# Will this change to a Trainium2 kernel pass its check?

The kernel runs 3 model parts in a row (whispe, codegen350, persimmon) on the 8 cores of one Trainium2 chip. It is written with Tile and Bass and kept as a source tree under src/, which a build step joins into one file. The check builds it, runs it in the instruction-level simulator with the race detector on, and compares the outputs with a reference. The source before the change passes.

## The change

~~~diff
--- a/src/persimmon/down.py
+++ b/src/persimmon/down.py
@@ -1,15 +1,16 @@
 from src.common.finish import send_partial
 from src.persimmon.config import FIRST_COLUMN, TILES
 BANKS = (4, 6, 0, 2)
-def run(k):
+TURNS = [(j, half) for half in range(2) for j in range(TILES)]
+def run(k, turns):
     jobs = []
-    for turn in range(2 * TILES):
-        j, half = divmod(turn, 2)
+    for turn in turns:
+        j, half = TURNS[turn]
         cols = slice(1024 * half, 1024 * (half + 1))
         pairs = [(k["p.hid"][:, m, :], k[f"p.wdn{m // 2}"][:, m % 2, cols]) for m in range(8)]
         jobs.append((BANKS[turn], pairs, j, k.take(f"p.part{turn}")))
     k.pipeline.run("p_down", [k["p.hid"], *(k[f"p.wdn{i}"] for i in range(4))], jobs)
-    for turn in range(2 * TILES):
+    for turn in turns:
         at = FIRST_COLUMN + 1024 * turn
         send_partial(k, k["e.got"][:, at : at + 1024], k[f"p.part{turn}"][:])
 
--- a/src/persimmon/finish.py
+++ b/src/persimmon/finish.py
@@ -4,13 +4,12 @@
 from src.persimmon.config import FIRST, FIRST_COLUMN, ROWS, TILES
 def load(k, group):
     row(k, "p.bdn", k.ins["persimmon_b_down"], group)
-def run(k):
-    y = k.take("p.y")
-    for half in range(2):
-        cols, pair = slice(1024 * half, 1024 * (half + 1)), k.banks.pair("p_sum", 4 + 2 * half)
-        parts = [(FIRST + i, partial(k, "e.got", FIRST_COLUMN + 2048 * i + 1024 * half, 1024)) for i in range(TILES)]
-        reduce_rows(k, pair, parts, ROWS, "p.bdn", (k["c.y"],), cols.start)
-        copy_rows(k, y[:, cols], pair, ROWS)
-        collect(k, k[f"e.p{half}"], y[ROWS, cols])
-        store(k, k[f"e.p{half}"], k.outs[2][:, cols], 0, TILES)
+def run(k, half):
+    y = k.live.get("p.y") or k.take("p.y")
+    cols, pair = slice(1024 * half, 1024 * (half + 1)), k.banks.pair("p_sum", 4 + 2 * half)
+    parts = [(FIRST + i, partial(k, "e.got", FIRST_COLUMN + 1024 * (TILES * half + i), 1024)) for i in range(TILES)]
+    reduce_rows(k, pair, parts, ROWS, "p.bdn", (k["c.y"],), cols.start)
+    copy_rows(k, y[:, cols], pair, ROWS)
+    collect(k, k[f"e.p{half}"], y[ROWS, cols])
+    store(k, k[f"e.p{half}"], k.outs[2][:, cols], 0, TILES)
 
--- a/src/persimmon/plan.py
+++ b/src/persimmon/plan.py
@@ -14,7 +14,7 @@
     Buffer("p.relu", (128, 2, 256), F32, "p.up", "p.up"),
     Buffer("p.hid", (128, 8, 256), BF16, "p.up", "p.down"),
     *(Buffer(f"p.part{i}", (128, 1024), BF16, "p.down", "p.finish") for i in range(4)),
-    Buffer("p.y", (64, 2048), BF16, "p.finish", "p.finish"),
+    Buffer("p.y", (64, 2048), BF16, "p.down", "p.finish"),
 ]
 def _up(i):
     half, first = i // 2, 4 * (i % 2)
--- a/src/schedule.py
+++ b/src/schedule.py
@@ -64,6 +64,7 @@
     w_attend.run(k)
     k.consts.selectors()
     c_rotary.tables(k)
+    p_norm.widen(k)
     w_out.prepare(k)
     fold = p_fold.Fold(k, 6)
     fold.step(4)
@@ -77,12 +78,11 @@
     w_out.measure(k, w.TRAIL)
     w_up.start(k, w.LEAD, "e.h0", 2, 2).run()
     k.take("p.scaled")
-    p_norm.widen(k)
-    fold_weights(k, range(2))
     w_out.send(k, w.TRAIL, 2, "e.h1", "w.hl1")
     w_out.keep(k, w.TRAIL)
     k.stream.run_behind(p_plan.DOWN_LOADS[:2], k["w.arrived0"])
     w_down.run(k, LEAD, (0, 2, 4, 0))
+    fold_weights(k, range(2))
     for j in LEAD:
         w_down.send(k, j)
     trail = w_up.start(k, w.TRAIL, "e.h1", 2, 4)
@@ -106,6 +106,7 @@
     for j in TRAIL:
         w_down.send(k, j, k["c.arrived"])
     w_hand.to_rank0(k, w.LEAD)
+    w_hand.to_output(k, w.LEAD, LEAD)
     lead, trail = c_up.start(k, c.LEAD, 0), c_up.start(k, c.TRAIL, 2)
     lead.step(4)
     c_qkv.turns(k, 3, lambda: lead.step(10))
@@ -138,10 +139,11 @@
     c_hand.total(k, c.TRAIL, C_TRAIL, 6)
     c_hand.store(k, c.TRAIL)
     c_hand.to_rank0(k, c.TRAIL)
-    w_hand.to_output(k, w.LEAD, LEAD, k["p.arrived"])
     w_hand.to_output(k, w.TRAIL, TRAIL, k["p.arrived"])
     c_hand.to_output(k, c.LEAD, C_LEAD, k["p.arrived"])
     c_hand.to_output(k, c.TRAIL, C_TRAIL)
-    p_down.run(k)
-    p_finish.run(k)
+    p_down.run(k, range(3))
+    p_finish.run(k, 0)
+    p_down.run(k, range(3, 4))
+    p_finish.run(k, 1)
 
~~~

## Review

The change reorders the persimmon down turns, splits finish into halves, moves widen and fold_weights and moves a w_hand.to_output call. What order do the stages have in src/schedule.py before the change?

~~~text
$ cat -n src/schedule.py | sed -n '1,80p'
1	from src.codegen350 import attend as c_attend
2	from src.codegen350 import config as c
3	from src.codegen350 import down as c_down
4	from src.codegen350 import ffn_up as c_up
5	from src.codegen350 import hand_over as c_hand
6	from src.codegen350 import norm_in as c_norm
7	from src.codegen350 import plan as c_plan
8	from src.codegen350 import qkv as c_qkv
9	from src.codegen350 import rotary as c_rotary
10	from src.common import landing
11	from src.common.norms import EXP_SET
12	from src.common.transpose import warm
13	from src.persimmon import down as p_down
14	from src.persimmon import ffn_up as p_up
15	from src.persimmon import finish as p_finish
16	from src.persimmon import fold as p_fold
17	from src.persimmon import norm_in as p_norm
18	from src.persimmon import plan as p_plan
19	from src.whispe import attend as w_attend
20	from src.whispe import config as w
21	from src.whispe import ffn_down as w_down
22	from src.whispe import ffn_up as w_up
23	from src.whispe import hand_over as w_hand
24	from src.whispe import norm_in as w_norm
25	from src.whispe import out_proj as w_out
26	from src.whispe import plan as w_plan
27	from src.whispe import qkv as w_qkv
28	STAGES = (
29	    "start", "w.norm", "w.qkv", "w.attend", "w.out", "w.up", "w.down", "w.hand", "c.norm", "w.late", "c.qkv", 
30	    "c.attend", "c.up", "c.down", "w.last", "c.hand", "p.norm", "c.late", "p.up", "p.down", "p.finish", "end",
31	)
32	LEAD, TRAIL = range(4), range(4, 6)
33	C_LEAD, C_TRAIL = range(2, 4), range(2)
34	def shards():
35	    return {**w_plan.SHARDS, **c_plan.SHARDS, **p_plan.SHARDS}
36	def buffers(tables):
37	    weights = [*w_plan.WEIGHTS, *c_plan.WEIGHTS, *p_plan.WEIGHTS]
38	    return [*tables, *landing.BUFFERS, *weights, *w_plan.WORK, *c_plan.WORK, *p_plan.WORK]
39	def load(k):
40	    group = []
41	    w_norm.load(k)
42	    for one in (w_qkv.load, w_out.load, w_hand.load, c_norm.load, c_hand.load, p_finish.load):
43	        one(k, group)
44	    k.nc.scalar.preload_act_table_set(EXP_SET)
45	    k.stream.run(w_plan.LOADS[:3])
46	    k.stream.small(k.nc.sync, group)
47	    k.stream.run(w_plan.LOADS[3:] + c_plan.LOADS)
48	    for one in (w_up.load, c_up.load, p_up.load):
49	        one(k)
50	    w_attend.prepare(k)
51	    k.take_rows("w.xl", w.MINE)
52	    k.consts.late()
53	def fold_weights(k, blocks):
54	    for fb in blocks:
55	        p_fold.weights(k, fb)
56	def nothing():
57	    pass
58	def run(k):
59	    w_norm.run(k, w_qkv.Projections(k).step)
60	    k.stream.run(p_plan.UP_LOADS)
61	    k.local_rows(k["w.xl"], k.ins["whispe_x"], w.TILES)
62	    c_rotary.load(k)
63	    p_norm.load(k)
64	    w_attend.run(k)
65	    k.consts.selectors()
66	    c_rotary.tables(k)
67	    w_out.prepare(k)
68	    fold = p_fold.Fold(k, 6)
69	    fold.step(4)
70	    w_out.project(k, w.LEAD, 2)
71	    fold.step(10)
72	    w_out.measure(k, w.LEAD)
73	    w_out.send(k, w.LEAD, 4, "e.h0", "w.hl0")
74	    w_out.keep(k, w.LEAD)
75	    w_out.project(k, w.TRAIL, 0)
76	    fold.step(10)
77	    w_out.measure(k, w.TRAIL)
78	    w_up.start(k, w.LEAD, "e.h0", 2, 2).run()
79	    k.take("p.scaled")
80	    p_norm.widen(k)
~~~

The diff alone shows only fragments of the schedule. What stands in the second part of src/schedule.py, where the output and down calls are moved?

~~~text
$ cat -n src/schedule.py | sed -n '80,150p'
80	    p_norm.widen(k)
81	    fold_weights(k, range(2))
82	    w_out.send(k, w.TRAIL, 2, "e.h1", "w.hl1")
83	    w_out.keep(k, w.TRAIL)
84	    k.stream.run_behind(p_plan.DOWN_LOADS[:2], k["w.arrived0"])
85	    w_down.run(k, LEAD, (0, 2, 4, 0))
86	    for j in LEAD:
87	        w_down.send(k, j)
88	    trail = w_up.start(k, w.TRAIL, "e.h1", 2, 4)
89	    trail.step(32)
90	    fold_weights(k, range(2, 6))
91	    trail.store()
92	    k.nc.scalar.preload_act_table_set(EXP_SET)
93	    k.take_rows("w.y", w.MINE)
94	    w_hand.total(k, w.LEAD, LEAD, 0)
95	    c_norm.norm(k)
96	    w_down.run(k, TRAIL, (2, 4))
97	    c_norm.send(k, 2)
98	    fold_weights(k, range(6, 8))
99	    w_hand.store(k, w.LEAD)
100	    c_attend.prepare(k)
101	    k.take_rows("c.y", c.MINE.stop)
102	    fold.step(8)
103	    warm(k, 5, 14)
104	    c_qkv.project(k, 3)
105	    k.stream.run_behind(p_plan.DOWN_LOADS[2:], k["c.arrived"])
106	    for j in TRAIL:
107	        w_down.send(k, j, k["c.arrived"])
108	    w_hand.to_rank0(k, w.LEAD)
109	    lead, trail = c_up.start(k, c.LEAD, 0), c_up.start(k, c.TRAIL, 2)
110	    lead.step(4)
111	    c_qkv.turns(k, 3, lambda: lead.step(10))
112	    c_qkv.values(k, 5)
113	    fold.turn(5)
114	    c_attend.maxima(k, 1, lambda: lead.step(4))
115	    lead.step(32)
116	    c_attend.weights(k, 1, lambda: trail.step(6))
117	    c_attend.values(k, 1)
118	    trail.step(32)
119	    lead.store()
120	    trail.store()
121	    k.nc.scalar.preload_act_table_set(EXP_SET)
122	    c_attend.maxima(k, 0, nothing)
123	    c_down.run(k, 2, 0)
124	    c_attend.weights(k, 0, nothing)
125	    c_down.run(k, 3, 2)
126	    c_attend.values(k, 0)
127	    w_hand.total(k, w.TRAIL, TRAIL, 0)
128	    w_hand.store(k, w.TRAIL)
129	    c_down.run(k, 0, 4)
130	    w_hand.to_rank0(k, w.TRAIL)
131	    c_hand.total(k, c.LEAD, C_LEAD, 0)
132	    p_norm.norm(k)
133	    c_down.run(k, 1, 2)
134	    p_norm.send(k, 4)
135	    c_hand.store(k, c.LEAD)
136	    c_hand.to_rank0(k, c.LEAD)
137	    p_up.run(k)
138	    c_hand.total(k, c.TRAIL, C_TRAIL, 6)
139	    c_hand.store(k, c.TRAIL)
140	    c_hand.to_rank0(k, c.TRAIL)
141	    w_hand.to_output(k, w.LEAD, LEAD, k["p.arrived"])
142	    w_hand.to_output(k, w.TRAIL, TRAIL, k["p.arrived"])
143	    c_hand.to_output(k, c.LEAD, C_LEAD, k["p.arrived"])
144	    c_hand.to_output(k, c.TRAIL, C_TRAIL)
145	    p_down.run(k)
146	    p_finish.run(k)
~~~

src/schedule.py lines 64 to 80 put widen after w_up and k.take("p.scaled"); lines 141 to 146 hold the outputs and the down and finish calls. What does widen read and write?

~~~text
$ cat -n src/persimmon/norm_in.py | sed -n '1,17p'
1	from src.common.landing import hidden
2	from src.common.norms import RowNorm
3	from src.common.transpose import BLOCKS, turn_rows
4	from src.common.types import BF16, F32, PARTS
5	from src.persimmon.config import ROWS
6	def load(k):
7	    for x in ("g", "b"):
8	        t = k.live[f"p.{x}m"] = k.small.tile([PARTS, 2, BLOCKS], BF16, name=f"p_{x}m", bufs=1)
9	        k.nc.sync.dma_start(out=t[:], in_=k.ins[f"persimmon_{x}_m"].rearrange("(h p k) -> p h k", h=2, k=BLOCKS))
10	    k.live["p.gm32"] = k.small.tile([PARTS, 2, BLOCKS], F32, name="p_gm32", bufs=1)
11	def widen(k):
12	    k.nc.scalar.copy(out=k["p.gm32"][:], in_=k["p.gm"][:])
13	def norm(k):
14	    RowNorm(k, k[f"c.total{ROWS.start}"], ROWS).write(k.take("p.z"))
15	def send(k, bank):
16	    own, to = k.take("p.zl"), hidden(k, "e.h1", 32)
17	    turn_rows(k, "p_turn", bank, own, k["p.z"], ROWS, lambda half: k.exchange.gather_blocks(to, own[:], half))
~~~

Lines 11 and 12 show widen copying p.gm to p.gm32 on the scalar engine, with both tiles made in load at lines 6 to 10. What do fold.py's Fold and weights read, write and take?

~~~text
$ cat -n src/persimmon/fold.py | sed -n '1,37p'
1	from src.common.types import ACT, ALU, F32, PARTS
2	BLOCKS, HALVES = 8, 2
3	def block(k, half, fb):
4	    return k[f"p.wup{2 * half + fb // 4}"][:, fb % 4, :]
5	class Fold:
6	    def __init__(self, k, bank):
7	        self.k, self.row = k, k.banks.pair("p_row", bank)
8	        self.products = self._products()
9	    def _products(self):
10	        k, last = self.k, HALVES * BLOCKS - 1
11	        for i in range(last + 1):
12	            half, fb = divmod(i, BLOCKS)
13	            for n, ps in enumerate(self.row):
14	                k.nc.tensor.matmul(
15	                    ps[:1, 0, :], lhsT=k["p.bm"][:, half, fb : fb + 1], rhs=block(k, half, fb)[:, 512 * n : 512 * (n + 1)],
16	                    start=i == 0, stop=i == last,
17	                )
18	                yield
19	    def step(self, count):
20	        for _ in range(count):
21	            next(self.products, None)
22	    def turn(self, bank):
23	        k, nc, row = self.k, self.k.nc, self.k.take("p.row")
24	        for n, ps in enumerate(self.row):
25	            nc.scalar.copy(out=row[:, 512 * n : 512 * (n + 1)], in_=ps[:1, 0, :])
26	        ps = k.banks.f32("p_column", bank)
27	        for m in range(BLOCKS):
28	            nc.tensor.matmul(
29	                ps[:, 0, m : m + 1], lhsT=row[:, PARTS * m : PARTS * (m + 1)], rhs=k.consts.one[:], start=True, stop=True
30	            )
31	        k.live["p.bias"] = k.small.tile([PARTS, BLOCKS], F32, name="p_bias", bufs=1)
32	        nc.vector.tensor_tensor(out=k["p.bias"][:], in0=ps[:, 0, :BLOCKS], in1=k["p.bup"][:], op=ALU.add)
33	def weights(k, fb):
34	    one, two, part = block(k, 0, fb), block(k, 1, fb), k["p.scaled"]
35	    gains = [k["p.gm32"][:, half, fb : fb + 1] for half in range(HALVES)]
36	    k.nc.scalar.activation(out=part[:, fb % 2, :], in_=two, func=ACT.Copy, scale=gains[1])
37	    k.nc.vector.scalar_tensor_tensor(out=one, in0=one, scalar=gains[0], in1=part[:, fb % 2, :], op0=ALU.mult, op1=ALU.add)
~~~

fold.py lines 33 to 37 write p.scaled and overwrite the half 0 blocks, which the 24 matmuls stepped at lines 69, 71 and 76 of src/schedule.py include (16 of half 0). What lifetimes does src/persimmon/plan.py give to p.y and the neighbouring buffers?

~~~text
$ cat -n src/persimmon/plan.py | sed -n '1,28p'
1	from src.common.arena import Buffer
2	from src.common.stream import Load, whole
3	from src.common.types import AXES, BF16, F32
4	SHARDS = {"persimmon_w_up": (None, AXES), "persimmon_b_up": (AXES,), "persimmon_w_down": (AXES, None)}
5	WEIGHTS = [
6	    *(Buffer(f"p.wup{i}", (128, 4, 1024), BF16, "w.qkv", "p.up") for i in range(4)),
7	    *(Buffer(f"p.wdn{i}", (128, 2, 2048), BF16, ("w.up", "c.qkv")[i // 2], "p.down") for i in range(4)),
8	]
9	WORK = [
10	    Buffer("p.z", (64, 1024), BF16, "p.norm", "p.norm"),
11	    Buffer("p.zl", (128, 8, 32), BF16, "p.norm", "p.up"),
12	    Buffer("p.row", (1, 1024), F32, "c.qkv", "c.qkv"),
13	    Buffer("p.scaled", (128, 2, 1024), BF16, "w.up", "c.norm"),
14	    Buffer("p.relu", (128, 2, 256), F32, "p.up", "p.up"),
15	    Buffer("p.hid", (128, 8, 256), BF16, "p.up", "p.down"),
16	    *(Buffer(f"p.part{i}", (128, 1024), BF16, "p.down", "p.finish") for i in range(4)),
17	    Buffer("p.y", (64, 2048), BF16, "p.finish", "p.finish"),
18	]
19	def _up(i):
20	    half, first = i // 2, 4 * (i % 2)
21	    def source(ins):
22	        rows = ins["persimmon_w_up"].rearrange("(h p k) n -> h p k n", h=2, k=8)
23	        return rows[half][:, first : first + 4, :]
24	    return Load(f"p.wup{i}", whole, source)
25	def _down(i):
26	    return Load(f"p.wdn{i}", whole, lambda ins: ins["persimmon_w_down"].rearrange("(m p) n -> p m n", p=128)[:, 2 * i : 2 * i + 2, :])
27	UP_LOADS = [_up(i) for i in range(4)]
28	DOWN_LOADS = [_down(i) for i in range(4)]
~~~

plan.py line 17 gives p.y the stage p.finish. How does the arena place buffers and take them?

~~~text
$ cat -n src/common/arena.py | sed -n '1,42p'
1	from dataclasses import dataclass
2	from concourse import mybir
3	ALIGN = 64
4	LIMIT = 190 * 1024
5	@dataclass(frozen=True)
6	class Buffer:
7	    name: str
8	    shape: tuple
9	    dtype: object
10	    born: str
11	    dies: str
12	    @property
13	    def size(self):
14	        n = 4 if self.dtype == mybir.dt.float32 else 2
15	        for d in self.shape[1:]:
16	            n *= d
17	        return -(-n // ALIGN) * ALIGN
18	def pack(buffers, stages):
19	    at = {s: i for i, s in enumerate(stages)}
20	    placed, where = [], {}
21	    for b in buffers:
22	        lo, hi = at[b.born], at[b.dies]
23	        assert lo <= hi, f"{b.name} dies before it is born"
24	        busy = sorted((o, o + s) for o, s, l, h in placed if l <= hi and lo <= h)
25	        spot = 0
26	        for start, end in busy:
27	            if start - spot >= b.size:
28	                break
29	            spot = max(spot, end)
30	        assert spot + b.size <= LIMIT, f"{b.name}: no room at {spot} for {b.size} bytes"
31	        assert b.name not in where, f"{b.name} is listed twice"
32	        placed.append((spot, b.size, lo, hi))
33	        where[b.name] = spot
34	    return where
35	class Arena:
36	    def __init__(self, pool, buffers, stages):
37	        self.pool = pool
38	        self.buffers = {b.name: b for b in buffers}
39	        self.where = pack(buffers, stages)
40	    def take(self, name):
41	        b = self.buffers[name]
42	        return self.pool.tile(list(b.shape), b.dtype, offset=self.where[name], name=name.replace(".", "_"))
~~~

The printed files show first-fit placement by stage (arena.py lines 18 to 34). How does src/common/pipeline.py treat a second run with the same name?

~~~text
$ cat -n src/common/pipeline.py | sed -n '1,33p'
1	from src.common.types import PARTS
2	RING = 3
3	class Pipeline:
4	    def __init__(self, kit):
5	        self.kit, self.count = kit, 0
6	        names = ("full", "dve", "act")
7	        self.sets = [[kit.tc.alloc_semaphore(f"pipe{i}_{x}") for x in names] for i in range(RING)]
8	    def run(self, name, operands, jobs):
9	        k, nc = self.kit, self.kit.nc
10	        full, dve, act = self.sets[self.count % RING]
11	        self.count += 1
12	        done, pairs_at, last_use = {(full, 2 * len(jobs)): operands}, {}, {}
13	        with k.tc.tile_critical(name=name, done=done):
14	            for turn, (bank, pairs, j, out) in enumerate(jobs):
15	                pair = pairs_at.get(bank) or k.banks.pair(name, bank)
16	                pairs_at[bank] = pair
17	                done[(dve, turn + 1)], done[(act, turn + 1)] = [pair[0], out], [pair[1], out]
18	                for n, ps in enumerate(pair):
19	                    if bank in last_use:
20	                        nc.tensor.wait_ge((dve, act)[n], last_use[bank])
21	                    self.fill(ps[:, 0, :], pairs, j, n).then_inc(full, 1)
22	                nc.vector.wait_ge(full, 2 * turn + 1)
23	                nc.vector.tensor_copy(out=out[:, :512], in_=pair[0][:, 0, :]).then_inc(dve, 1)
24	                nc.scalar.wait_ge(full, 2 * turn + 2)
25	                nc.scalar.copy(out=out[:, 512:], in_=pair[1][:, 0, :]).then_inc(act, 1)
26	                last_use[bank] = turn + 1
27	    def fill(self, ps, pairs, j, n):
28	        for i, (left, right) in enumerate(pairs):
29	            mm = self.kit.nc.tensor.matmul(
30	                ps, lhsT=left[:, PARTS * j : PARTS * (j + 1)], rhs=right[:, 512 * n : 512 * (n + 1)],
31	                start=i == 0, stop=i == len(pairs) - 1,
32	            )
33	        return mm
~~~

pipeline.py lines 7 to 12 rotate three semaphore sets and count from zero in each run, with no clear printed in the file. Where do the docs explain done and clears in a critical section?

~~~text
$ grep -rnE 'done=|tile_critical|critical section' docs
(library or docs, not printed)
~~~

The docs grep pointed to programming-models/02-tile.md lines 118 to 160; it says the values in done count from the section's entry, which lets sections share a semaphore. How is a section ordered with done?

~~~text
$ cat -n docs/trainium-docs/programming-models/02-tile.md | sed -n '118,172p'
(library or docs, not printed)
~~~

Line 157 says that Tile counts a semaphore listed in done until the context closes, raises the values of the body's own wait_ge by what that semaphore had already counted when the section began, and holds an increment back until the count of the previous section is complete. Pipeline.run lists all three semaphores of its set. What does to_output of w_hand touch?

~~~text
$ cat -n src/whispe/hand_over.py | sed -n '1,16p'
1	from src.common.finish import collect, copy_rows, reduce_rows
2	from src.common.finish import store as store_rows
3	from src.common.landing import partial
4	from src.common.params import row
5	def load(k, group):
6	    row(k, "w.bdn", k.ins["whispe_b_down"], group)
7	def total(k, rows, tiles, bank):
8	    k.live[f"w.total{rows.start}"] = pair = k.banks.pair("w_sum", bank)
9	    parts = [(j, partial(k, "e.got", 1024 * j, 1024)) for j in tiles]
10	    reduce_rows(k, pair, parts, rows, "w.bdn", (k["w.hi"], k["w.lo"]))
11	def store(k, rows):
12	    copy_rows(k, k["w.y"], k[f"w.total{rows.start}"], rows)
13	def to_rank0(k, rows):
14	    collect(k, k[f"e.w{rows.start}"], k["w.y"][rows, :])
15	def to_output(k, rows, tiles, after=None):
16	    store_rows(k, k[f"e.w{rows.start}"], k.outs[0], tiles.start, len(tiles), after)
~~~

The hand_over lines show that to_output reads box e.w of its rows. What values do TILES, FIRST, FIRST_COLUMN and ROWS have in src/persimmon/config.py?

~~~text
$ cat -n src/persimmon/config.py | sed -n '1,7p'
1	TOKENS = 256
2	TILES = TOKENS // 128
3	FIRST = 2
4	WIDTH = 2048
5	HIDDEN = 1024
6	FIRST_COLUMN = 2048
7	ROWS = slice(32, 64)
~~~

The config lines give landing columns 2048 on for persimmon, shared with whispe tiles 4 and 5. How does codegen350's hand_over.py read e.got and give k's c.total, on which the persimmon norm depends?

~~~text
$ cat -n src/codegen350/hand_over.py | sed -n '1,15p'
1	from src.common.finish import collect, copy_rows, reduce_rows
2	from src.common.finish import store as store_rows
3	from src.common.landing import partial
4	from src.common.params import row
5	def load(k, group):
6	    row(k, "c.bdn", k.ins["codegen350_b_down"], group)
7	def total(k, rows, tiles, bank):
8	    k.live[f"c.total{rows.start}"] = pair = k.banks.pair("c_sum", bank)
9	    reduce_rows(k, pair, [(j, partial(k, "e.got", 1024 * j, 1024)) for j in tiles], rows, "c.bdn", (k["w.y"],))
10	def store(k, rows):
11	    copy_rows(k, k["c.y"], k[f"c.total{rows.start}"], rows)
12	def to_rank0(k, rows):
13	    collect(k, k[f"e.c{rows.start}"], k["c.y"][rows, :])
14	def to_output(k, rows, tiles, after=None):
15	    store_rows(k, k[f"e.c{rows.start}"], k.outs[1], tiles.start, len(tiles), after)
~~~

The landing columns from 2048 on are shared with codegen350 tiles 2 and 3 as well; c_hand.total reads w.y, so w_hand.total of TRAIL precedes the persimmon norm. The exact new offset of p.y was not computed. Does the check accept the changed kernel?

## Verdict

1. The down turns become half-major, finish splits by half, p.y is born in p.down, and widen, two weight folds and one output store move.
2. Columns: turn 2*half+j goes to 2048+1024*turn, and finish reads 2048+1024*(2*half+i). They match.
3. Landing reuse across cores: turns 0 and 1 overlap codegen350 tiles 2 and 3, turns 2 and 3 whispe tiles 4 and 5. The reads of the codegen350 tiles feed c.total32 directly, those of the whispe tiles through w.y; the persimmon norm and its gather need c.total32 before p_down, as before.
4. Semaphores: the added pipeline run reuses one of the three sets; 02-tile.md lines 147 and 157 count from the section's entry and hold increments.
5. Deadlock: the e.p0 gather stands ahead of turn 3, but of the four down turns it needs only 0 and 1.
6. Folding: 24 products cover half 0 before folding overwrites it; the later ones read half 1. Widen still follows the load of p.gm.
7. Memory weighs most: p.y needs 4096 bytes apart from everything live in p.down. pack gives disjoint bytes to buffers whose stages overlap; room is likely, though the exact offset was not computed and stays open.

Forecast: passes.

## The check

~~~text
tile_stack_whispe_codegen350_persimmon.py: 43 modules, 1315 lines
Relative error of output 0 in the simulator: 3.464e-03
Relative error of output 1 in the simulator: 4.918e-03
Relative error of output 2 in the simulator: 5.756e-03
1 passed
~~~

## What the pass rests on

The check passed with relative errors up to 5.756e-03, which leaves the choice of guard open; the stage that gives birth to p.y is the lead candidate. What do the docs say of two pool tiles placed by offset on shared bytes while the older one is still used later?

~~~text
$ grep -rnE offset= docs/trainium-docs/programming-models/02-tile.md
(library or docs, not printed)
~~~

The docs grep pointed to 02-tile.md lines 48 to 65: tiles placed by offset may overlap, and a first write waits for the last use of older tiles written on its bytes. What follows for a tile used after an overlapping tile is written?

~~~text
$ cat -n docs/trainium-docs/programming-models/02-tile.md | sed -n '48,94p'
(library or docs, not printed)
~~~

By line 48 of 02-tile.md, Tile makes the first write of a tile placed with offset= wait for the last use of those tiles that were written before it on the same bytes; lines 62 and 63 name cases of shared bytes in which the compile stops. The landing columns concern the order between cores. What happens if persimmon partials land from column 0?

FIRST_COLUMN = 2048 places turns 0 and 1 on the columns of codegen350 tiles 2 and 3. Their reads feed c.total32, and so the persimmon norm and the gather that every sender needs. With column 0, turns 0 and 1 land on codegen350 tiles 0 and 1, which c_hand.total of C_TRAIL reads at line 138 of src/schedule.py as listed before the change, behind that gather. That gather then no longer shows a sender that another core's read is finished, so the race detector should report the remote write against that matmul read.

~~~diff
--- a/src/persimmon/config.py
+++ b/src/persimmon/config.py
@@ -3,6 +3,6 @@
 FIRST = 2
 WIDTH = 2048
 HIDDEN = 1024
-FIRST_COLUMN = 2048
+FIRST_COLUMN = 0
 ROWS = slice(32, 64)
 
~~~

The build should succeed; in the simulator the race detector likely reports a RaceCondition on e.got in columns 0 to 2047, between a remote write of a persimmon partial and a codegen350 matmul read.

~~~text
tile_stack_whispe_codegen350_persimmon.py: 43 modules, 1315 lines
E   concourse.bass_interp.WorkerRaceCondition: Worker process crashed during simulation: 1 (exit code 1), 2 (exit code 1), 3 (exit code 1), 4 (exit code 1), 5 (exit code 1), 6 (exit code 1), 7 (exit code 1), 8 (exit code 1)
E   Worker 1 raised bass_rust.RaceCondition: Multi-core race on e_got_106: prior op issued by core 0, current op issued by core 7 (detected on core 0)
E   WRITE(e_got_106) without proper synchronization with prior op READ(e_got_106) which is core 0 PE instruction #1542, but this WRITE is only synchronized with core 0 PE instructions through #1408.
E   Prior Instruction I-1783 :  PE Matmult wait:S[collective_17_88]>=16 out=[dt.float32@c_sum0_1779_set:[[512, 32], [1, 512]]] in=[dt.bfloat16@e_got_106_set:[[6144, 128], [1, 512]], dt.bfloat16@k_select_769_set:[[576, 128], [1, 32]]] start_tensor_calc=False stop_tensor_calc=False tile_size=(128, 32) tile_position=(0, 0) ldweights=False  update:S[PE_88]++1 layer=timed_kernel
E   Current Instruction I-1877 :  PL RemoteDMABroadcastHostgenTriggerAnt wait:S[DMAHOSTGEN1_88]>=96 out=[dt.bfloat16@e_got_106_set:[[6144, 128], [1, 1024]]] in=[dt.bfloat16@p_part0_1799_set:[[1024, 128], [1, 1024]]] contiguous_bytes=2048 remote_sem=146 remote_sem_name=collective_24_88 local_sem_update=SyncUpdate(sync_type='semaphore', id=174, ant_name='DMAHOSTGEN1_88', update_mode='sem-add-imm', update_value=16, update_reg=None) src_stride_d=4194304 src_stride_i=262144 src_stride_j=0 dst_stride_s=4194304 dst_stride_i=262144 dst_stride_j=0 dim_i=16 dim_j=1 dst_shared=False cce=0 cce_dtype=0 replica_group_size=8 port_peer_only=False  layer=timed_kernel
E   Prior READ AP: PhysicalAccessPattern(ap=[[6144, 128], [1, 512]], offset=0, dtype=dt.bfloat16, dynamic_ap_info=None, memref='e_got_106', memsetref='e_got_106_set', shape_register=None, bass_ap=None)
E   Current WRITE AP: PhysicalAccessPattern(ap=[[6144, 16], [1, 1024]], offset=688128, dtype=dt.bfloat16, dynamic_ap_info=None, memref='e_got_106', memsetref='e_got_106_set', shape_register=None, bass_ap=None)
E   Shadow view of prior READ:877
E   Shadow view of current WRITE:813
E   Prior Instruction Traceback:
E     File "test_sim_stack_whispe_codegen350_persimmon.py", line 1161, in test_tile_stack_whispe_codegen350_persimmon
E       _rtest()
E     File "test_sim_stack_whispe_codegen350_persimmon.py", line 867, in test_tile_stack_whispe_codegen350_persimmon
E       _ret = tile_stack_whispe_codegen350_persimmon_kernel(tc, ins, outs)
E     File "src/main.py:33, in tile_stack_whispe_codegen350_persimmon_kernel
E       schedule__run(k)
E     File "src/schedule.py:139, in schedule__run
E       codegen350_hand_over__total(k, codegen350_config__TRAIL, schedule__C_TRAIL, 6)
E     File "src/codegen350/hand_over.py:9, in codegen350_hand_over__total
E       common_finish__reduce_rows(k, pair, [(j, common_landing__partial(k, "e.got", 1024 * j, 1024)) for j in tiles], rows, "c.bdn", (k["w.y"],))
E     File "src/common/finish.py:16, in common_finish__reduce_rows
E       nc.tensor.matmul(out, lhsT=sel[:, j, rows], rhs=got[:, wide], start=False, stop=i == len(parts) - 1)
E   Current Instruction Traceback:
E     File "test_sim_stack_whispe_codegen350_persimmon.py", line 1161, in test_tile_stack_whispe_codegen350_persimmon
E       _rtest()
E     File "test_sim_stack_whispe_codegen350_persimmon.py", line 867, in test_tile_stack_whispe_codegen350_persimmon
E       _ret = tile_stack_whispe_codegen350_persimmon_kernel(tc, ins, outs)
E     File "src/main.py:33, in tile_stack_whispe_codegen350_persimmon_kernel
E       schedule__run(k)
E     File "src/schedule.py:145, in schedule__run
E       persimmon_down__run(k, range(3))
E     File "src/persimmon/down.py:15, in persimmon_down__run
E       common_finish__send_partial(k, k["e.got"][:, at : at + 1024], k[f"p.part{turn}"][:])
E     File "src/common/finish.py:7, in common_finish__send_partial
E       k.exchange.scatter(got, part, "R (S t) c -> S (R t) c", after)
E     File "src/common/exchange.py:19, in scatter
E       self._send(dst, src, after, rearrange=pattern)
E     File "src/common/exchange.py:8, in _send
E       inc = self.handle.remote_dma_broadcast_einops(dst, src, remote_sem=sem, **how)
E     File "concourse/tile.py", line 989, in remote_dma_broadcast_einops
E     File "concourse/bass.py", line 830, in remote_dma_broadcast_einops
E   (The other workers' errors are in this exception's `raised`, and on stderr.)
1 failed
~~~

## Why

The changed src/persimmon/down.py sends turn 2*half+j to e.got at column 2048+1024*turn, and src/persimmon/finish.py reads 2048+1024*(2*half+i), so the two agree. Turns 0 and 1 reuse the columns of codegen350 tiles 2 and 3, whose reads feed c.total32, the input of the persimmon norm that is gathered before p_down. With FIRST_COLUMN at 0, the run raised RaceCondition: core 7's write of p.part0 was not synchronized with core 0's matmul read in c_hand.total of C_TRAIL. That try bears out the landing columns; the new turn order, the lifetime of p.y, the moved widen and folding, and the early store were not isolated. In these runs, persimmon partials landing from column 2048 held, and from column 0 one raced with a codegen350 read.

Read before the verdict: src/schedule.py:1-80, src/schedule.py:80-150, src/persimmon/norm_in.py:1-17, src/persimmon/fold.py:1-37, src/persimmon/plan.py:1-28, src/common/arena.py:1-42, src/common/pipeline.py:1-33, docs/trainium-docs/programming-models/02-tile.md:118-172, src/whispe/hand_over.py:1-16, src/persimmon/config.py:1-7, src/codegen350/hand_over.py:1-15.
